# Will this change to a Trainium2 kernel pass its check?

The kernel runs 3 model parts in a row (bitnet, griffin, tinyllama) on the 8 cores of one Trainium2 chip. It is written with Tile and Bass and kept as a source tree under src/, which a build step joins into one file. The check builds it, runs it in the instruction-level simulator with the race detector on, and compares the outputs with a reference. The source before the change passes.

## The change

~~~diff
--- a/src/common/stream.py
+++ b/src/common/stream.py
@@ -1,6 +1,6 @@
 from concourse import bass
 from src.common.lines import Line, section
-RING = 8
+RING, DEPTH = 8, 4
 SHARE = 16384
 THIN = 4096
 def near_far(f, t, src, view, cols=slice(None), out=slice(None)):
@@ -17,7 +17,7 @@
         self.turn = 0
         self.fine = False
     def issue(self, s, loads, after=None, engine=None, share=SHARE):
-        landed = []
+        landed, flight = [], []
         engine = engine or self.f.nc.sync
         if after and loads:
             engine.wait_ge(after[0].sem, after[1])
@@ -27,7 +27,9 @@
             if line.at:
                 engine.wait_ge(line.sem, line.at)
             for out, src in (piece for part in parts for piece in self.pieces(*part, share)):
-                line.up(engine.dma_start(out=out, in_=src), 16)
+                if self.fine and len(flight) == DEPTH:
+                    engine.wait_ge(*flight.pop(0))
+                flight.append((line.sem, line.up(engine.dma_start(out=out, in_=src), 16)))
             s.finish(line, line.at, tensor)
             landed.append((line, line.at))
         return landed
--- a/src/schedule.py
+++ b/src/schedule.py
@@ -34,7 +34,7 @@
     f.vectors = f.place("vector", vectors.PLAN)
     with f.tc.manual_schedule(engines=ORDERED):
         bitnet(f, m, b, w, g, gw, e)
-        returned = griffin(f, b, g, gw, e, t, tw)
+        returned = griffin(f, b, g, gw, e, t, tw, griffin_loads.hidden(f, gw))
         tinyllama(f, e, t, tw, *returned)
 def bitnet(f, m, b, w, g, gw, e):
     hidden, lower = bitnet_loads.gate_weights(f, w), bitnet_loads.down_weights(f, w)
@@ -83,6 +83,7 @@
         wire.hops(pieces, STAGGERED)
         prepare.run(f, g)
         warm.wait(f, "hid", 8)
+        f.stream.load("behind_hid", griffin_loads.hidden(f, gw)[:2], behind=[b.remG])
         down.run(f, b, w, g)
         halves(wire, (g.xG0, g.xG1), (g.z0, g.z1), "s0 s1 r0 r1 h0 h1 q0 q1", rows=((g.stats0, g.row0), (g.stats1, g.row1)))
         down.run_rest(f, b, w)
@@ -101,21 +102,20 @@
     pieces = [Piece(landing, source[:]) for landing, source in zip(landings, sources)]
     pieces += [Piece(landing, row[:1, :], place=lambda t, r: t[r % 4 : r % 4 + 1]) for landing, row in rows]
     wire.hops(pieces, [("shrq".index(step[0]) % 2 + 1, int(step[1]) + 2 * (step[0] in "rq")) for step in order.split()], **home)
-def griffin(f, b, g, w, e, t, tw):
+def griffin(f, b, g, w, e, t, tw, hidden):
     k, _ = tiny_loads.past(f, e)
-    hidden = griffin_loads.hidden(f, w)
     with gather(f, spreads=[g.uG0, g.uG1]) as wire:
-        f.stream.load("behind_x0", griffin_loads.out(f, w) + hidden[:1], behind=g.xG1, share=THIN)
+        f.stream.load("behind_x0", griffin_loads.out(f, w) + hidden[2:3], behind=g.xG1)
         branches.run(f, g, w)
         halves(wire, (g.uG0, g.uG1), (g.u0, g.u1), "s0 h0 s1 h1")
         warm.wait(f, "u", 8, bank=1)
     with gather(f, spreads=[g.mG0, g.mG1, g.zG0, g.zG1, g.stats0, g.stats1], hops=2) as wire:
-        f.stream.load("behind_u", hidden[1:3], behind=g.uG1, share=THIN)
+        f.stream.load("behind_u", hidden[3:] + griffin_loads.down(f, w)[:1], behind=g.uG1)
         gates.run(f, g, w)
         halves(wire, (g.mG0, g.mG1), (g.m0, g.m1), "s0 h0 s1 h1")
         f.ids.read(f.nc.scalar)
         warm.wait(f, "m", 12)
-        f.stream.load("behind_m", hidden[3:], behind=g.mG1, share=THIN)
+        f.stream.load("behind_m", griffin_loads.down(f, w)[1:], behind=g.mG1, share=THIN)
         griffin_mix_out.run(f, g, w, b.y, 0)
         griffin_mix_out.run(f, g, w, b.y, 1)
         halves(wire, (g.zG0, g.zG1), (g.zz0, g.zz1), "s0 h0 s1 h1 r0 r1 q0 q1", rows=((g.stats0, g.row0), (g.stats1, g.row1)))
@@ -123,13 +123,13 @@
     own, last = f.place("griffin_back", griffin_back.PLAN), griffin_back.landing(f)
     hidG = (g.hidG10, g.hidG11, g.hidG00, g.hidG01)
     with gather(f, spreads=[*hidG, t.xG, e.stats], hops=2) as wire:
-        f.stream.load("behind_z1", [k] + griffin_loads.down(f, w) + tiny_loads.queries(f, tw)[:1], behind=g.zG1[:1])
+        f.stream.load("behind_z1", [k] + tiny_loads.queries(f, tw), behind=g.zG1[:1])
         griffin_gate_up.run(f, g, w)
         pieces = [Piece(landing, hid[:]) for landing, hid in zip(hidG, (g.hid10, g.hid11, g.hid00, g.hid01))]
         wire.hops(pieces, ((1, 0), (1, 1), (2, 0), (2, 1), (1, 2), (2, 2), (1, 3), (2, 3)))
         tiny_prepare.rotation(f, t)
         tiny_prepare.turn_keys(f, e, (0, 1, 2, 3), (1, 2, 3, 0))
-        late = tiny_loads.keys_values(f, tw) + tiny_loads.queries(f, tw)[1:] + tiny_loads.past(f, e)[1:]
+        late = tiny_loads.keys_values(f, tw) + tiny_loads.past(f, e)[1:]
         f.stream.load("behind_hid2", late, behind=[g.hidG11[0]])
         griffin_down.second(f, g, w, e)
         exchange(wire, (t.xG,), (e.z,), row=(e.stats, e.row))
~~~

## Review

The change moves weight loads to earlier points and adds a depth limit in Stream.issue. This read is to find out what the whole of src/common/stream.py does with waits, lines and the fine flag.

~~~text
$ cat -n src/common/stream.py | sed -n '1,80p'
1	from concourse import bass
2	from src.common.lines import Line, section
3	RING = 8
4	SHARE = 16384
5	THIN = 4096
6	def near_far(f, t, src, view, cols=slice(None), out=slice(None)):
7	    half, parts = src.shape[0] // 2, []
8	    for other in (False, True):
9	        rows = src[bass.ds(f.ids.die(f.nc.sync, other) * half, half), cols]
10	        n = t.shape[1] // 2
11	        parts.append((t[:, n * other : n * (other + 1), out], view(rows)))
12	    return (t, parts)
13	class Stream:
14	    def __init__(self, f):
15	        self.f = f
16	        self.ring = [Line(f.tc, f"load{i}") for i in range(RING)]
17	        self.turn = 0
18	        self.fine = False
19	    def issue(self, s, loads, after=None, engine=None, share=SHARE):
20	        landed = []
21	        engine = engine or self.f.nc.sync
22	        if after and loads:
23	            engine.wait_ge(after[0].sem, after[1])
24	        for tensor, parts in loads:
25	            line = self.ring[self.turn % RING]
26	            self.turn += 1
27	            if line.at:
28	                engine.wait_ge(line.sem, line.at)
29	            for out, src in (piece for part in parts for piece in self.pieces(*part, share)):
30	                line.up(engine.dma_start(out=out, in_=src), 16)
31	            s.finish(line, line.at, tensor)
32	            landed.append((line, line.at))
33	        return landed
34	    def pieces(self, out, src, share):
35	        if not self.fine or len(out.shape) != 3 or out.shape[0] < 64:
36	            return [(out, src)]
37	        rows = out.shape[1]
38	        count = min(rows, max(1, round(rows * (out.shape[0] // 16 * out.shape[2] * 2) / share)))
39	        spans = [slice(rows * k // count, rows * (k + 1) // count) for k in range(count)]
40	        return [(out[:, span], src[:, span]) for span in spans]
41	    def load(self, name, loads, engine=None, behind=(), share=SHARE):
42	        with section(self.f, name) as s:
43	            if behind:
44	                sp = self.f.nc.sync
45	                sp.keepalive_nop([sp.lower_ap(t[:]) for t in behind])
46	            self.issue(s, loads, engine=engine, share=share)
47	            if behind:
48	                s.finish(self.ring[(self.turn - 1) % RING], self.ring[(self.turn - 1) % RING].at, *behind)
~~~

Issue waits before a load where its line already has a count, and once for after where it is given, and puts all pieces of one load on one line; when fine is set, the added code waits for the count stored after an earlier piece, which can be an intermediate count of its line. Hazards named: an intermediate count reachable by other increments, and SP order blocking. Where is fine set, and who uses the stream?

~~~text
$ grep -rnE '\.fine\b|stream\.|\.issue\(|Stream\(' src
src/schedule.py:41:    f.stream.load("bitnet_tokens", bitnet_loads.tokens(f, m), engine=f.nc.scalar)
src/schedule.py:42:    f.stream.load("bitnet_first", [vectors.first_load(f)])
src/schedule.py:45:    f.stream.load("bitnet_tables", bitnet_loads.tables(f, m), engine=f.nc.scalar)
src/schedule.py:50:    f.stream.load("bitnet_heads", bitnet_loads.heads(f, w))
src/schedule.py:53:    f.stream.fine = True
src/schedule.py:76:    f.stream.load("behind_z", lower + griffin_loads.branches(f, gw), behind=b.zG2[:1])
src/schedule.py:80:        f.stream.load("behind_gate", griffin_loads.gate_r(f, gw) + griffin_loads.gate_i(f, gw), share=THIN)
src/schedule.py:108:        f.stream.load("behind_x0", griffin_loads.out(f, w) + hidden[:1], behind=g.xG1, share=THIN)
src/schedule.py:113:        f.stream.load("behind_u", hidden[1:3], behind=g.uG1, share=THIN)
src/schedule.py:118:        f.stream.load("behind_m", hidden[3:], behind=g.mG1, share=THIN)
src/schedule.py:126:        f.stream.load("behind_z1", [k] + griffin_loads.down(f, w) + tiny_loads.queries(f, tw)[:1], behind=g.zG1[:1])
src/schedule.py:133:        f.stream.load("behind_hid2", late, behind=[g.hidG11[0]])
src/schedule.py:148:    f.stream.load("behind_x3", tiny_loads.out(f, w), behind=t.xG)
src/common/lines.py:16:    lines = f.engines + f.stream.ring
src/common/frame.py:14:        self.stream = Stream(self)
src/common/stream.py:18:        self.fine = False
src/common/stream.py:35:        if not self.fine or len(out.shape) != 3 or out.shape[0] < 64:
src/common/stream.py:46:            self.issue(s, loads, engine=engine, share=share)
src/bitnet/attend.py:80:        f.stream.issue(s, rides)
~~~

The stream lines showed the counts come from Line.up and the ends from s.finish. This read is to find out what Line.up returns, and what section and finish do.

~~~text
$ cat -n src/common/lines.py | sed -n '1,80p'
1	from contextlib import contextmanager
2	class Line:
3	    def __init__(self, tc, name):
4	        self.sem, self.at = tc.alloc_semaphore(name), 0
5	    def up(self, inst, by=1):
6	        inst.then_inc(self.sem, by)
7	        self.at += by
8	        return self.at
9	class Section:
10	    def __init__(self):
11	        self.done = {}
12	    def finish(self, line, value, *tensors):
13	        self.done.setdefault((line.sem, value), []).extend(t[:] for t in tensors)
14	@contextmanager
15	def section(f, name):
16	    lines = f.engines + f.stream.ring
17	    for line in lines:
18	        line.at = 0
19	    s = Section()
20	    with f.tc.tile_critical(name=name, done=s.done):
21	        yield s
22	        for line in lines:
23	            if line.at:
24	                s.done.setdefault((line.sem, line.at), [])
~~~

The diff moves griffin hidden and down loads in src/schedule.py. This read is to find out the order of sections before the moved loads.

~~~text
$ cat -n src/schedule.py | sed -n '1,80p'
1	from src.bitnet import attend, down, gate_up, hand_back, lift, mix_out
2	from src.bitnet import loads as bitnet_loads
3	from src.bitnet.config import GROUPS
4	from src.bitnet.config import SPEC as BITNET_SPEC
5	from src.bitnet.plan import BACK, FRONT, WEIGHTS
6	from src.common import consts, tables, vectors, warm
7	from src.common.exchange import Piece, gather
8	from src.common.frame import ORDERED
9	from src.common.stream import THIN
10	from src.griffin import branches, gates, prepare
11	from src.griffin import down as griffin_down
12	from src.griffin import gate_up as griffin_gate_up
13	from src.griffin import hand_back as griffin_back
14	from src.griffin import loads as griffin_loads
15	from src.griffin import mix_out as griffin_mix_out
16	from src.griffin.config import SPEC as GRIFFIN_SPEC
17	from src.griffin.plan import PLAN as GRIFFIN
18	from src.griffin.plan import WEIGHTS as GRIFFIN_WEIGHTS
19	from src.tinyllama import attend as tiny_attend
20	from src.tinyllama import loads as tiny_loads
21	from src.tinyllama import mix_out as tiny_mix_out
22	from src.tinyllama import prepare as tiny_prepare
23	from src.tinyllama import qkv, residual
24	from src.tinyllama.config import SPEC as TINYLLAMA_SPEC
25	from src.tinyllama.config import TOKENS as LAST
26	from src.tinyllama.plan import EARLY, LATE
27	from src.tinyllama.plan import WEIGHTS as TINYLLAMA_WEIGHTS
28	SPECS = {**BITNET_SPEC, **GRIFFIN_SPEC, **TINYLLAMA_SPEC}
29	STAGGERED = ((1, 0), (1, 1), (2, 0), (1, 2), (2, 1), (1, 3), (2, 2), (2, 3))
30	def run(f):
31	    m, b, w = f.place("front", FRONT), f.place("back", BACK), f.place("bitnet_w", WEIGHTS)
32	    g, gw = f.place("griffin", GRIFFIN), f.place("griffin_w", GRIFFIN_WEIGHTS)
33	    e, t, tw = f.place("early", EARLY), f.place("late", LATE), f.place("tinyllama_w", TINYLLAMA_WEIGHTS)
34	    f.vectors = f.place("vector", vectors.PLAN)
35	    with f.tc.manual_schedule(engines=ORDERED):
36	        bitnet(f, m, b, w, g, gw, e)
37	        returned = griffin(f, b, g, gw, e, t, tw)
38	        tinyllama(f, e, t, tw, *returned)
39	def bitnet(f, m, b, w, g, gw, e):
40	    hidden, lower = bitnet_loads.gate_weights(f, w), bitnet_loads.down_weights(f, w)
41	    f.stream.load("bitnet_tokens", bitnet_loads.tokens(f, m), engine=f.nc.scalar)
42	    f.stream.load("bitnet_first", [vectors.first_load(f)])
43	    f.ids.read(f.nc.sync)
44	    tables.load_alone(f, tables.LOGS)
45	    f.stream.load("bitnet_tables", bitnet_loads.tables(f, m), engine=f.nc.scalar)
46	    consts.make(f)
47	    tiny_prepare.mask(f, e)
48	    lift.clear(f, m)
49	    f.ids.read(f.nc.vector)
50	    f.stream.load("bitnet_heads", bitnet_loads.heads(f, w))
51	    vectors.turn(f, True)
52	    lift.run(f, m, w)
53	    f.stream.fine = True
54	    mixed, mine = (m.mixG0, m.mixG1, m.mixG2, m.mixG3), (m.mix0, m.mix1, m.mix2, m.mix3)
55	    with gather(f, spreads=[(t, t) for t in mixed] + [b.zG0, b.zG1, b.zG2, b.stats], hops=3, spares=[m.spare[:]]) as wire:
56	        large = bitnet_loads.out_weights(f, w) + hidden[:1]
57	        small = bitnet_loads.own_columns(f, m) + vectors.rest_loads(f, 3)
58	        attend.first(f, m, w, [load for pair in zip(large, small) for load in pair] + hidden[1:])
59	        attend.step(f, m, w, 0)
60	        attend.step(f, m, w, 1)
61	        exchange_heads(f, wire, m, mixed, mine, (0, 1))
62	        down.clear_repeats(f, w)
63	        attend.step(f, m, w, 2)
64	        attend.last_softmax(f, m)
65	        f.ids.read(f.nc.tensor)
66	        mix_out.early(f, m, w, 0)
67	        attend.last_values(f, m)
68	        mix_out.early(f, m, w, 1)
69	        exchange_heads(f, wire, m, mixed, mine, (2, 3))
70	        lift.turn_own(f, m)
71	        vectors.turn(f, False)
72	        prepare.taps(f, g)
73	        mix_out.early(f, m, w, 2)
74	        mix_out.last(f, m, b, w)
75	        exchange(wire, (b.zG0, b.zG1, b.zG2), (b.z0, b.z1, b.z2), row=(b.stats, b.row))
76	    f.stream.load("behind_z", lower + griffin_loads.branches(f, gw), behind=b.zG2[:1])
77	    warm.wait(f, "z", 10)
78	    with gather(f, spreads=[b.hidG0, b.hidG1, b.hidG2, (b.remG, b.remG), g.xG0, g.xG1, g.stats0, g.stats1], hops=2) as wire:
79	        gate_up.run(f, b, w)
80	        f.stream.load("behind_gate", griffin_loads.gate_r(f, gw) + griffin_loads.gate_i(f, gw), share=THIN)
~~~

Those lines showed that fine turns True at src/schedule.py line 53 and no other printed line sets it after, and that Line.up returns the running count. src/griffin/loads.py defines out, hidden and down. How many loads does each list hold, of what tiles, and does indexing [2:3], [3:] and [:1] cover each once?

~~~text
$ cat -n src/griffin/loads.py | sed -n '1,45p'
1	from src.common.stream import near_far
2	def piece(f, t, name, j, count):
3	    return near_far(f, t, f.ins[name], lambda rows: rows.rearrange("(r j p) c -> j p r c", j=count, p=128)[j])
4	def pieces(f, tensors, name):
5	    return [piece(f, t, name, j, len(tensors)) for j, t in enumerate(tensors)]
6	def narrow_pieces(f, tensors, name):
7	    loads = []
8	    for j, t in enumerate(tensors):
9	        parts = []
10	        for at in range(0, t.shape[2], 256):
11	            view = lambda rows: rows.rearrange("(r j p) c -> j p r c", j=len(tensors), p=128)[j]
12	            parts += near_far(f, t, f.ins[name], view, slice(at, at + 256), slice(at, at + 256))[1]
13	        loads.append((t, parts))
14	    return loads
15	def branches(f, w):
16	    u, y = pieces(f, (w.wu0, w.wu1), "griffin_w_u"), pieces(f, (w.wy0, w.wy1), "griffin_w_y")
17	    return [u[0], y[0], u[1], y[1]]
18	def gate_r(f, w):
19	    return pieces(f, (w.wr0, w.wr1), "griffin_w_r")
20	def gate_i(f, w):
21	    return pieces(f, (w.wi0, w.wi1), "griffin_w_i")
22	def out(f, w):
23	    return pieces(f, (w.wo0, w.wo1), "griffin_w_o")
24	def hidden(f, w):
25	    g, u = narrow_pieces(f, (w.wmg0, w.wmg1), "griffin_w_mgate"), narrow_pieces(f, (w.wmu0, w.wmu1), "griffin_w_mup")
26	    return [g[0], u[0], g[1], u[1]]
27	def down(f, w):
28	    return pieces(f, (w.wmd0, w.wmd1, w.wmd2, w.wmd3), "griffin_w_mdown")
~~~

The lists hold four hidden loads, two out loads and four down loads, so the new slices take each hidden and each down load once. Moving the rest of queries ahead to behind_z1 could meet live tiles: where does src/tinyllama/plan.py place wq?

~~~text
$ cat -n src/tinyllama/plan.py | sed -n '1,60p'
1	from src.common.arena import F32, landing
2	EARLY = {
3	    **landing("stats", "fix", 5408, [4, 48], F32),
4	    "row": ("last", 19648, [1, 48], F32),
5	    "z": ("fix", 5792, [128, 2, 48]),
6	    "mask": ("fix", 5984, [128, 2, 24]),
7	    "sq": ("last", 19456, [128, 2, 48]),
8	    "k": ("deep", 0, [128, 24, 320]),
9	    "v": ("deep", 15360, [128, 5, 24, 64]),
10	    "kT": ("tail", 0, [128, 12, 640]),
11	    "x": ("front", 14176, [64, 256]),
12	}
13	LATE = {
14	    **landing("xG", "stem", 16384, [128, 4, 2, 48]),
15	    "mixG": ("front", 1536, [128, 4, 8, 24]),
16	    "yG": ("front", 3072, [64, 8, 256]),
17	    "rbc": ("front", 7168, [128, 24], F32),
18	    "qn": ("front", 7264, [128, 4, 24]),
19	    "kvn": ("front", 7456, [128, 24]),
20	    "q": ("front", 7520, [128, 6, 96]),
21	    "k2": ("front", 8672, [128, 24]),
22	    "v2": ("front", 8736, [24, 2, 64]),
23	    "p0": ("front", 8992, [128, 664]),
24	    "p1": ("front", 10336, [128, 664]),
25	    "pT": ("front", 11680, [128, 5, 192]),
26	    "pTn": ("front", 13600, [24, 192]),
27	    "mix": ("front", 13984, [128, 4, 24]),
28	    "y": ("front", 14688, [64, 256]),
29	    "part": ("front", 15200, [128, 8], F32),
30	    "peak": ("front", 15232, [128, 2], F32),
31	    "total": ("front", 15264, [128, 2], F32),
32	    "inv": ("front", 15296, [128, 2], F32),
33	    "rot": ("front", 15360, [128, 128]),
34	}
35	WEIGHTS = {
36	    "wq0": ("last", 0, [128, 8, 512]),
37	    "wq1": ("last", 8192, [128, 8, 512]),
38	    "wkv": ("deep", 30720, [128, 16, 128]),
39	    "wo": ("front", 24576, [128, 16, 256]),
40	}
~~~

Bytes of wq0 and wq1 are last 0 to 16383. The heaviest hazard is the DEPTH wait: it can wait on an intermediate count of a line whose later pieces are in flight. How do the docs rule on waits below the total on a DMA semaphore?

~~~text
$ grep -rnE '(semaphore race|race detector|out of order|any order|16 (queues|engines|rings)|intermediate|partial(ly)? (count|sum)|same queue)' docs
(library or docs, not printed)
~~~

docs/trainium-docs/engines/05-dma-engines.md lines 149 to 152 say that the engines of a DMA with then_inc(sem, 16) count up separately, and that only the full 16 means that all its data has landed. Do the lines after 152 name how the race detector treats a shared semaphore with two transfers in flight?

~~~text
$ cat -n docs/trainium-docs/engines/05-dma-engines.md | sed -n '140,165p'
(library or docs, not printed)
~~~

Line 152 says that with two transfers in flight on one semaphore a wait meant for the first can pass before it has fully landed, since early increments of the later one fill the count, and no line said that the detector reports it. The rides at src/bitnet/attend.py line 80 also pass through Stream.issue after fine turns True. Do they now meet the DEPTH wait?

~~~text
$ cat -n src/bitnet/attend.py | sed -n '62,100p'
62	    nc.scalar.wait_ge(f.act.sem, n)
63	    n = f.act.up(nc.scalar.activation(out=inv[:], in_=inv[:], func=ACT.Exp, scale=-1.0))
64	    nc.vector.wait_ge(f.act.sem, n)
65	    nc.vector.wait_ge(f.pe.sem, ready[1])
66	    n = f.dve.up(nc.vector.tensor_tensor(out=out[:], in0=mixed[:, :320], in1=inv[:], op=OP.mult))
67	    s.finish(f.dve, n, out, inv, mixed)
68	def bufs(m, head):
69	    return ((m.swap0, m.t10, m.t20, m.q0), (m.swap1, m.t11, m.t21, m.q1))[head % 2]
70	def soften(f, m, s, head, scored):
71	    p, peak = ((m.p0, m.peak0), (m.p1, m.peak1))[head % 2]
72	    groups = [(n, at_pe, [(r, p[:n, at : at + r.shape[1]])]) for r, at, (_, n), at_pe in zip(score_rows(f, head), SPANS, TILES, scored)]
73	    ready = peaks(f, s, groups, peak, banks=BANKS)
74	    return exps(f, s, groups, ready, peak, None, [p, *f.banks[2 * (head % 2) : 2 * (head % 2) + 2]])
75	def first(f, m, w, rides):
76	    with section(f, "bitnet_attend_first") as s:
77	        made = turn_tables(f, m, s)
78	        rotate(f, m, s, f.banks[3], *bufs(m, 1)[:3], m.k, tables=made, scale=SCALE)
79	        ready = project(f, m, w, s, 0)
80	        f.stream.issue(s, rides)
81	        values(f, m, s)
82	        rotate(f, m, s, f.banks[4], *bufs(m, 0), ready=ready)
83	def step(f, m, w, i):
84	    with section(f, f"bitnet_attend{i}") as s:
85	        scored = score(f, m, s, i)
86	        ready = project(f, m, w, s, i + 1)
87	        soft = soften(f, m, s, i, scored)
88	        rotate(f, m, s, f.banks[4 + (i + 1) % 2], *bufs(m, i + 1), ready=ready)
89	        mix(f, m, s, i, turn(f, m, s, i, soft))
90	def last_softmax(f, m):
91	    with section(f, "bitnet_attend3") as s:
92	        soften(f, m, s, 3, score(f, m, s, 3))
93	def last_values(f, m):
94	    with section(f, "bitnet_attend_mix3") as s:
95	        mix(f, m, s, 3, turn(f, m, s, 3))
~~~

In src/bitnet/attend.py line 80 the rides pass through issue after fine turned True, so the DEPTH wait reaches them too. The rides of line 80, but for vectors.rest_loads, come from src/bitnet/loads.py: this search is to find the parts that out_weights and gate_weights give each load.

~~~text
$ grep -rnE 'def |near_far|return|append|parts' src/bitnet/loads.py
3:from src.common.stream import near_far
4:def tokens(f, m):
6:    return [(t, [(t[:n, :], x[t0 : t0 + n, :])]) for t, (t0, n) in zip((m.x0, m.x1, m.x2), TILES)]
7:def tables(f, m):
8:    parts = []
10:        parts.append((m.cs[:, i, 0:2, :], f.ins[name][0:256, :].rearrange("(t p) e -> p t e", p=128)))
11:        parts.append((m.cs[0:64, i, 2, :], f.ins[name][256:320, :]))
12:    return [(m.cs, parts)]
13:def own_columns(f, m):
17:    parts = [(m.xo[:, 0:2, :], own[0:256, :].rearrange("(t p) c -> p t c", p=128)), (m.xo[0:64, 2, :], own[256:320, :])]
20:    return [(m.xo, parts), (m.xs, both)]
21:def heads(f, w):
27:        parts = [(t[:, :, 128 * j : 128 * (j + 1)], s[rows, bass.ds(group * 128, 128)].rearrange("(k p) c -> p k c", p=128)) for j, s in enumerate((k, v))]
28:        loads.append((t, parts))
31:        loads.append((t, [(t[:], q[1280 * half : 1280 * (half + 1), bass.ds(group * 512 + 256 * pair, 256)].rearrange("(k p) c -> p k c", p=128))]))
32:    return loads
33:def columns(f, t, rows):
35:    return [(t[:, :, 0:256], rows(bass.ds(pid * 256, 256))), (t[:, :, 256:384], rows(bass.ds(pair * 128 + 2048, 128)))]
36:def out_weights(f, w):
39:        loads.append((t, columns(f, t, lambda cols: src[:, cols].rearrange("(g h p) c -> h p g c", h=4, p=128)[h])))
40:    return loads
41:def gate_weights(f, w):
46:        part = lambda t, src, cols, out: near_far(f, t, src[rows, :], view, cols, out)[1]
48:    return loads
49:def down_weights(f, w):
55:        loads.append((t, [(o[skip:], s) for cols, out in own for o, s in near_far(f, t, src, view, cols, out)[1]]))
56:    parts = []
59:        parts += [(w.wd3[rows, :, out], src[:, cols].rearrange("(s o q) c -> o q s c", o=2, q=SHARE)[odd][REST_AT:]) for cols, out in own]
60:    return loads + [(w.wd3, parts)]
~~~

The bytes of wq0 and wq1, in last 0 to 16383, stay open: which tiles of src lie in zone last?

~~~text
$ grep -rnE '"last"' src
src/griffin/plan.py:12:        **landing(f"stats{_h}", "last", 16384 + 1024 * _h, [4, 128], F32),
src/griffin/plan.py:13:        f"row{_h}": ("last", 18432 + 512 * _h, [1, 128], F32),
src/griffin/plan.py:41:    "wu": ("last", 0, 2, 256),
src/griffin/plan.py:42:    "wy": ("last", 8192, 2, 256),
src/common/arena.py:14:    "last": 21184,
src/tinyllama/plan.py:4:    "row": ("last", 19648, [1, 48], F32),
src/tinyllama/plan.py:7:    "sq": ("last", 19456, [128, 2, 48]),
src/tinyllama/plan.py:36:    "wq0": ("last", 0, [128, 8, 512]),
src/tinyllama/plan.py:37:    "wq1": ("last", 8192, [128, 8, 512]),
src/bitnet/plan.py:16:    "spare": ("last", 20224, [16, 4, 8, 8]),
src/bitnet/plan.py:41:    **landing("stats", "last", 16384, [4, 480], F32),
~~~

The zone list shows wu and wy as the other tiles in last 0 to 16383. A byte hazard still open is wq1 over wy: which lines of src/griffin read wy or wu, so that their order before behind_z1 can be weighed?

~~~text
$ grep -rnE '\bw\.(wy|wu)[01]|\bwy[01]?\b' src/griffin
src/griffin/plan.py:42:    "wy": ("last", 8192, 2, 256),
src/griffin/branches.py:27:        s.finish(f.pe, f.pe.at, w.wu0, w.wy0, w.wu1, w.wy1, *g.xG0, *g.xG1)
src/griffin/branches.py:31:    banks, weights = (U, (w.wu0, w.wu1)) if which == "u" else (Y, (w.wy0, w.wy1))
src/griffin/loads.py:16:    u, y = pieces(f, (w.wu0, w.wu1), "griffin_w_u"), pieces(f, (w.wy0, w.wy1), "griffin_w_y")
~~~

src/griffin/branches.py line 27 finishes wu and wy on PE in the branches section, ahead of behind_z1 at src/schedule.py line 126. No line said that the detector reports such a count, so the answer rests on the documented hazard. Does the check stop at the DEPTH wait?

## Verdict

1. The change issues griffin and tinyllama weights earlier and, once fine is True (src/schedule.py line 53), makes the issuing engine wait for the fourth piece back.
2. Bytes: for wq0 and wq1, last 0 to 16383 is shared with wu and wy, finished at src/griffin/branches.py line 27, before src/schedule.py line 126.
3. Slices: hidden has four loads and down four, each still taken once.
4. Order: SP waits for its own earlier transfers, which likely finish.
5. Count, the heaviest risk: before, line 28 of src/common/stream.py waited only for a line's full count. Several pieces share one line, as they already did; new is a wait for the count after a single piece. A narrow_pieces load has two column halves in two parts each, at least four pieces. The next piece then waits for 16 while the line has at least 64 outstanding. docs/trainium-docs/engines/05-dma-engines.md line 152 says another transfer's early increments can meet such a count. Rides at src/bitnet/attend.py line 80 likely meet it first.
6. No line said that the detector reports it, but this likely ends as a semaphore race.

Forecast: semaphore race.

## The check

~~~text
tile_stack_bitnet_griffin_tinyllama.py: 44 modules, 1829 lines
E   concourse.bass_interp.WorkerRaceCondition: Worker process crashed during simulation: 1 (exit code 1), 2 (exit code 1), 3 (exit code 1), 4 (exit code 1), 5 (exit code 1), 6 (exit code 1), 7 (exit code 1), 8 (exit code 1)
E   Worker 1 raised bass_rust.SemaphoreRace: SP (I-41219) waits for semaphore $108 load3 >= 32, which can be met by SP (I-621) (incremented it to 32) and also by SP (I-622) (incremented it to 48): on hardware the wait may pass after either.
E   (The other workers' errors are in this exception's `raised`, and on stderr.)
1 failed
~~~

## Finding the cause

The check stopped with SemaphoreRace on SP: a wait for load3 at 32 can be met by I-621 (to 32) or I-622 (to 48). Which tiles and source lines do check.log's lines name for I-621, I-622 and I-41219?

~~~text
$ grep -rnE 'I-621\b|I-622\b|I-41219|stream\.py|attend\.py' check.log
29:bass_rust.SemaphoreRace: SP (I-41219) waits for semaphore $108 load3 >= 32, which can be met by SP (I-621) (incremented it to 32) and also by SP (I-622) (incremented it to 48): on hardware the wait may pass after either.
43:bass_rust.SemaphoreRace: SP (I-41219) waits for semaphore $108 load3 >= 32, which can be met by SP (I-621) (incremented it to 32) and also by SP (I-622) (incremented it to 48): on hardware the wait may pass after either.
57:bass_rust.SemaphoreRace: SP (I-41219) waits for semaphore $108 load3 >= 32, which can be met by SP (I-621) (incremented it to 32) and also by SP (I-622) (incremented it to 48): on hardware the wait may pass after either.
71:bass_rust.SemaphoreRace: SP (I-41219) waits for semaphore $108 load3 >= 32, which can be met by SP (I-621) (incremented it to 32) and also by SP (I-622) (incremented it to 48): on hardware the wait may pass after either.
85:bass_rust.SemaphoreRace: SP (I-41219) waits for semaphore $108 load3 >= 32, which can be met by SP (I-621) (incremented it to 32) and also by SP (I-622) (incremented it to 48): on hardware the wait may pass after either.
99:bass_rust.SemaphoreRace: SP (I-41219) waits for semaphore $108 load3 >= 32, which can be met by SP (I-621) (incremented it to 32) and also by SP (I-622) (incremented it to 48): on hardware the wait may pass after either.
113:bass_rust.SemaphoreRace: SP (I-41219) waits for semaphore $108 load3 >= 32, which can be met by SP (I-621) (incremented it to 32) and also by SP (I-622) (incremented it to 48): on hardware the wait may pass after either.
127:bass_rust.SemaphoreRace: SP (I-41219) waits for semaphore $108 load3 >= 32, which can be met by SP (I-621) (incremented it to 32) and also by SP (I-622) (incremented it to 48): on hardware the wait may pass after either.
142:E   Worker 1 raised bass_rust.SemaphoreRace: SP (I-41219) waits for semaphore $108 load3 >= 32, which can be met by SP (I-621) (incremented it to 32) and also by SP (I-622) (incremented it to 48): on hardware the wait may pass after either.
~~~

check.log repeats the one message and names no source line for the pair, so the source order has to say it. One side is open: how does Tile's tile_critical treat a done semaphore still raised by transfers of an earlier section?

~~~text
$ grep -rnE 'tile_critical|done\b.*(sem|value)|class .*Critical' lib/concourse/tile.py
(library or docs, not printed)
~~~

lib/concourse/tile.py only mentions tile_critical at lines 660, 2653 and 2657, none on done semaphores. What do the docs say about the done argument?

~~~text
$ grep -rnE 'def tile_critical|tile_critical\(.*done|`done`|done=' docs/trainium-docs/programming-models/02-tile.md
(library or docs, not printed)
~~~

docs/trainium-docs/programming-models/02-tile.md lines 140 to 149 give the rule: values count from the section's entry. Do lines 140 to 162 say that the section waits for an earlier section's increments to the same semaphore?

~~~text
$ cat -n docs/trainium-docs/programming-models/02-tile.md | sed -n '134,164p'
(library or docs, not printed)
~~~

Line 157 of 02-tile.md says that, for a semaphore listed in done=, Tile raises the values in the body's own wait_ge by what the semaphore's count was on entering, and holds an increment back until the count of the section before is complete, so both increments likely belong to one section. Does waiting for the full count of the fourth load back let the kernel pass?

The message names SP's wait for load3 at 32, which I-621 meets by raising the count to 32 and I-622 by raising it to 48. Both are likely pieces of one load issued by Stream.issue in src/common/stream.py, the first likely among the rides of src/bitnet/attend.py line 80. Each piece adds 16 to the line of its load, so a load of several pieces has them in flight together on one semaphore. The added flight list stores the count after each piece, and the added wait_ge uses such a count while later pieces of the same load may still raise it. Before the change, the wait in the loop over the loads named a line's full count before reuse. The added wait in the piece loop set this off.

~~~diff
--- a/src/common/stream.py
+++ b/src/common/stream.py
@@ -17,7 +17,7 @@
         self.turn = 0
         self.fine = False
     def issue(self, s, loads, after=None, engine=None, share=SHARE):
-        landed, flight = [], []
+        landed = []
         engine = engine or self.f.nc.sync
         if after and loads:
             engine.wait_ge(after[0].sem, after[1])
@@ -26,10 +26,10 @@
             self.turn += 1
             if line.at:
                 engine.wait_ge(line.sem, line.at)
+            if self.fine and len(landed) >= DEPTH:
+                engine.wait_ge(landed[-DEPTH][0].sem, landed[-DEPTH][1])
             for out, src in (piece for part in parts for piece in self.pieces(*part, share)):
-                if self.fine and len(flight) == DEPTH:
-                    engine.wait_ge(*flight.pop(0))
-                flight.append((line.sem, line.up(engine.dma_start(out=out, in_=src), 16)))
+                line.up(engine.dma_start(out=out, in_=src), 16)
             s.finish(line, line.at, tensor)
             landed.append((line, line.at))
         return landed
~~~

The kernel likely passes: each depth wait names the full count of the load four back, and that line takes no new increments before the wait, since the ring holds eight lines and DEPTH is four. The remaining risk is an order that the earlier loads open, such as a stall on SP.

~~~text
tile_stack_bitnet_griffin_tinyllama.py: 44 modules, 1829 lines
Relative error of output 0 in the simulator: 6.042e-03
Relative error of output 1 in the simulator: 7.666e-03
Relative error of output 2 in the simulator: 7.685e-03
1 passed
~~~

The fix was run again with one part left out at a time (lines of the changed kernel):
- src/common/stream.py:20: not needed, the check passes without it.
- src/common/stream.py:29: not needed, the check passes without it.
- src/common/stream.py:30: needed, the last part left.

What is left of the fix, which passes:

~~~diff
--- a/src/common/stream.py
+++ b/src/common/stream.py
@@ -27,9 +27,7 @@
             if line.at:
                 engine.wait_ge(line.sem, line.at)
             for out, src in (piece for part in parts for piece in self.pieces(*part, share)):
-                if self.fine and len(flight) == DEPTH:
-                    engine.wait_ge(*flight.pop(0))
-                flight.append((line.sem, line.up(engine.dma_start(out=out, in_=src), 16)))
+                line.up(engine.dma_start(out=out, in_=src), 16)
             s.finish(line, line.at, tensor)
             landed.append((line, line.at))
         return landed
~~~

## Why

In src/common/stream.py, Stream.issue adds 16 to one load line for each piece of a load. With fine set and four pieces listed in flight, the change made the issuing engine wait for the oldest piece's count, even where later pieces had been issued on the same line. The run raised SemaphoreRace: SP's wait for load3 >= 32 could be met by I-621 (to 32) or by I-622 (to 48). The message names no tile, so the load is not isolated. Taking out the added wait and the flight append, with the moved loads kept, passed; so did a wait for the full count of the load four back. In these runs of Stream.issue, waiting for a count partway through a load's issued pieces failed; waiting for the count after its last piece held.

Read before the verdict: src/common/stream.py:1-80, src/common/lines.py:1-80, src/schedule.py:1-80, src/griffin/loads.py:1-45, src/tinyllama/plan.py:1-60, docs/trainium-docs/engines/05-dma-engines.md:140-165, src/bitnet/attend.py:62-100.
